# Will this change to a Trainium2 kernel pass its check?

The kernel runs 3 model parts in a row (vith, stable3, phimoe) on the 8 cores of one Trainium2 chip. It is written with Tile and Bass and kept as a source tree under src/, which a build step joins into one file. The check builds it, runs it in the instruction-level simulator with the race detector on, and compares the outputs with a reference. The source before the change passes.

## The change

~~~diff
--- a/src/common/consts.py
+++ b/src/common/consts.py
@@ -1,4 +1,4 @@
-from src.common.types import AX, BF, EPS, F32, NEG, OP
+from src.common.types import AX, BF, EPS, F32, I32, NEG, ONE, OP
 COLS = {"g_a": (0, 10), "b_a": (10, 10), "g_m": (20, 10), "b_m": (30, 10), "b_up": (40, 5), "g_s": (45, 20), "b_s": (65, 20), "g_p": (85, 16), "b_p": (101, 16)}
 TENSORS = {
     "eye": (0, (128, 128), BF, 0, 8),
@@ -24,7 +24,9 @@
     pool.affine_select(t.eye[:], t.zero[:], pattern=[[-1, 128]], compare_op=OP.not_equal, fill=1.0, base=0, channel_multiplier=1).then_inc(s.cst, 1)
     pool.affine_select(t.low[:], t.zero[:], pattern=[[-1, 128]], compare_op=OP.is_ge, fill=NEG, base=0, channel_multiplier=1)
     pool.affine_select(t.lowT[:], t.zero[:], pattern=[[1, 128]], compare_op=OP.is_ge, fill=NEG, base=0, channel_multiplier=-1)
-    pool.memset(t.qk[:], 1.0).then_inc(s.cst, 1)
+    for heads, pair in ((slice(0, 2), 0), (slice(2, 4), ONE)):
+        pool.memset(t.qk[:, :, heads, 80:82].bitcast(I32), pair)
+    pool.memset(t.qk[:, :, :, 82:].bitcast(I32), 0).then_inc(s.cst, 1)
     pool.affine_select(t.upper[:], t.zero[:], pattern=[[-1, 128]], compare_op=OP.is_ge, fill=1.0, base=0, channel_multiplier=1)
     pool.memset(t.one_all[:], 1.0).then_inc(s.cst, 1)
     dve.memset(t.eps[:, 0:1], EPS)
@@ -33,6 +35,7 @@
     dve.memset(t.sel[:], 0.0)
     dve.memset(t.rows4[:], 0.0)
     dve.memset(t.bcol[:], 0.0)
+    dve.memset(t.bcol_a[:], 0.0)
     dve.memset(t.v[:, :, :, 80:81], 1.0).then_inc(s.cst_d, 1)
 def make_sel(k):
     t, s, dve = k.t, k.s, k.dve
--- a/src/common/sections.py
+++ b/src/common/sections.py
@@ -1,6 +1,6 @@
 TILES = {
     "first": (
-        "eye low lowT one_row sel cols colf eps st mv rcp upper one_all zero b_qkv row_qkv hT xn w_raw w_qkv xs qk v "
+        "eye low lowT one_row sel cols colf eps st mv rcp upper one_all zero b_qkv row_qkv bcol_a hT xn w_raw w_qkv xs qk v "
         "qkT P w_o w_up w_down own b_o b_down xo got mix mT h2 h2T x1 all2 hid0 hid1 part0 part1 part2 inbox y0 n1 nT row3 "
         "bcol rows4 angles raw3 w3 tmp3 alln hn w_o3 gates gates_f chosen chosen_b count route pick pick_g back gates_all "
         "chosen_all w_gate0 w_gate1 w_gate1b w_upm cs sn P3a0 P3a1 P3b0 P3b1 part3 qkT3 qk3 v3 mix3 inbox3 mT3 rot turn "
--- a/src/common/sems.py
+++ b/src/common/sems.py
@@ -3,7 +3,7 @@
     "d_full", "d_free",
     "mark",
     "cst", "cst_d",
-    "colf", "wsc", "wsq",
+    "colf", "wsc", "wsv",
     "n_st", "n_ag", "n_sd", "n_rs", "n_xn",
     "rv",
     "cb_a", "cb_d",
--- a/src/common/types.py
+++ b/src/common/types.py
@@ -1,6 +1,7 @@
 from concourse import mybir
 BF, F32 = mybir.dt.bfloat16, mybir.dt.float32
 FN, OP, AX = mybir.ActivationFunctionType, mybir.AluOpType, mybir.AxisListType
+I32, ONE = mybir.dt.int32, 0x3F80
 EPS, SCALE, NEG = 1e-6, 0.111803399, -(2.0**100)
 ALL = [list(range(8))]
 
--- a/src/stable3/attend.py
+++ b/src/stable3/attend.py
@@ -36,5 +36,5 @@
     pe.wait_ge(s.d_free, max(d - 1, 0))
     pieces = [(sums[:, h, :], tile(weights_of(k, i, h // 2), h % 2, j), T.v3[:, j, h, :], j == 0, j == i) for h in range(HEADS) for j in range(i + 1)]
     multiply(k, pieces).then_inc(s.d_full, 1)
-    return weigh(k, d, 2 + i, sums, 4, T.mix3[:, i, :320].rearrange("p (h e) -> p h e", e=80))
+    return weigh(k, d, 4 + i, sums, 4, T.mix3[:, i, :320].rearrange("p (h e) -> p h e", e=80))
 
--- a/src/stable3/qkv.py
+++ b/src/stable3/qkv.py
@@ -1,10 +1,8 @@
-from concourse import mybir
 from src.common.exchange import GAIN
 from src.common.flip import blocks
 from src.common.stream import N
-from src.common.types import OP
+from src.common.types import I32, ONE, OP
 from src.stable3.config import HEADS, KT
-I32, ONE = mybir.dt.int32, 0x3F80
 def order_tokens(k, g):
     s, T = k.s, k.t
     k.pool.wait_ge((s.r_n1, s.r_n2)[g], GAIN)
--- a/src/vith/attend.py
+++ b/src/vith/attend.py
@@ -1,30 +1,36 @@
 from src.common.flip import blocks
 from src.common.softmax import exp_scores, lift, neg_max, weigh
 from src.common.types import AX
-def row_max(k, h, i, d, after_a):
+def queries(n):
+    return n // 2, n % 2, slice(n % 2 * 384, n % 2 * 384 + 384)
+def row_max(k, n, i, d, after_a):
     T, ps = k.t, k.pd[d % 2]
+    h, u, _ = queries(n)
+    i += 3 * u
     k.pe.wait_ge(k.s.a_free, after_a)
-    pieces = [(ps[:, u, :384], T.qkT[:80, h, i * 128 : i * 128 + 128], T.qkT[:80, 2 + h, u * 384 : u * 384 + 384], True, True) for u in range(2)]
+    pieces = [(ps[:, x, :384], T.qkT[:, h, i * 128 : i * 128 + 128], T.qkT[:, 2 + h, x * 384 : x * 384 + 384], True, True) for x in range(2)]
     return neg_max(k, d, pieces, ps[:, :, :384], T.qk[:, i, h, 80:81], AX.XY)
-def lift_half(k, h, u, d, after):
+def lift_part(k, n, d, after):
     T, out = k.t, blocks(k.pd[d % 2], 3, 128)
+    h, u, cols = queries(n)
     rows = [T.qk[:, 3 * u + i, h, :] for i in range(3)]
-    return lift(k, d, after, out, rows, out[:81].rearrange("p i n -> p (i n)"), T.qkT[:81, h, u * 384 : u * 384 + 384])
-def weights(k, h, j, a, after):
+    return lift(k, d, max(after, d - 1), out, rows, out.rearrange("p i n -> p (i n)"), T.qkT[:, h, cols])
+def weights(k, n, j, a, after):
     T, ps = k.t, k.pa[a % 2]
+    h, _, cols = queries(n)
     k.pe.wait_ge(k.s.d_free, after)
-    pieces = [(ps[:, u, :384], T.qkT[:81, 2 + h, j * 128 : j * 128 + 128], T.qkT[:81, h, u * 384 : u * 384 + 384], True, True) for u in range(2)]
-    return exp_scores(k, a, pieces, [(T.P[:, h, j].rearrange("p (u n) -> p u n", u=2), ps[:, :, :384])])
-def values(k, h, js, d, after_a):
+    pieces = [(ps[:, x, :384], T.qkT[:, 2 + h, j * 256 + x * 128 : j * 256 + x * 128 + 128], T.qkT[:, h, cols], True, True) for x in range(2)]
+    return exp_scores(k, a, pieces, [(T.P[:, h, 2 * j : 2 * j + 2, cols], ps[:, :, :384])])
+def values(k, n, d, after_a):
     s, T, pe = k.s, k.t, k.pe
-    sums = k.pd[d % 2][:, 0, :486].rearrange("p (i e) -> p i e", e=81)
+    h, u, _ = queries(n)
+    sums = k.pd[d % 2][:, 0, :243].rearrange("p (i e) -> p i e", e=81)
     pe.wait_ge(s.a_free, after_a)
     pe.wait_ge(s.d_free, max(d - 1, 0))
-    for j in js:
-        for i in range(6):
-            op = pe.matmul(sums[:, i, :], T.P[:, h, j, i * 128 : i * 128 + 128], T.v[:, j, h, :], start=j == 0 and i == 0, stop=j == 5, skip_group_check=True)
-    if js[-1] < 5:
-        return d
+    for j in range(6):
+        for i in range(3):
+            lo = (3 * u + i) * 128
+            op = pe.matmul(sums[:, i, :], T.P[:, h, j, lo : lo + 128], T.v[:, j, h, :], start=j == 0 and i == 0, stop=j == 5, skip_group_check=True)
     op.then_inc(s.d_full, 1)
-    return weigh(k, d, h, sums, 6, T.mix[:, :, h * 80 : h * 80 + 80])
+    return weigh(k, d, n, sums, 3, T.mix[:, 3 * u : 3 * u + 3, h * 80 : h * 80 + 80])
 
--- a/src/vith/load.py
+++ b/src/vith/load.py
@@ -12,18 +12,22 @@
         load(k, f"x{i}", t.xs[:, i], I["vith_x"][i * 128 : i * 128 + 128, :])
     def w(n):
         load(k, f"w_{n}", t.w_raw[:, "qkv".index(n)], I[f"vith_w_{n}"].rearrange("(p j) n -> p j n", p=128))
+    def b(n):
+        row(k, f"b_{n}", t.b_qkv[:, "qkv".index(n)], I[f"vith_b_{n}"])
     x(0)
     x(1)
     column(k, "g_a", I["vith_g_a"])
     column(k, "b_a", I["vith_b_a"])
-    for n in "kv":
-        w(n)
-    for n in "kv":
-        row(k, f"b_{n}", t.b_qkv[:, "qkv".index(n)], I[f"vith_b_{n}"])
-    for i in range(2, 6):
-        x(i)
-    row(k, "b_q", t.b_qkv[:, 0], I["vith_b_q"])
     w("q")
+    w("k")
+    b("q")
+    b("k")
+    x(2)
+    x(3)
+    w("v")
+    b("v")
+    x(4)
+    x(5)
 def second(k):
     t, I = k.t, k.ins
     k.pid = k.sp.partition_id()
--- a/src/vith/order.py
+++ b/src/vith/order.py
@@ -17,83 +17,70 @@
     stable3_load.early(k)
     load.third(k)
     consts.make(k)
-    warm.start(k, 80)
+    warm.start(k, 70)
+    warm.table(k, FN.Exp)
     consts.make_sel(k)
     for t in range(2):
         embed.stats(k, t)
-    for t in range(2):
-        embed.center(k, t, 0)
+    embed.center(k, 0, 0)
+    prep.bias_columns(k)
     prep.to_float(k, 0, 20, N["b_a"], 1)
-    prep.scale_weights(k, k.dve, "kv", range(6), k.s.wsc)
-    prep.scale_weights(k, k.act, "kv", range(6, 10), k.s.wsc)
+    prep.scale_weights(k, k.dve, "qk", range(6), k.s.wsc)
+    prep.scale_weights(k, k.act, "qk", range(6, 10), k.s.wsc)
     exchange.hello(k)
+    embed.center(k, 1, 0)
+    embed.stats(k, 2)
     a = d = 0
-    flipped, held = [], []
+    flipped, rows = [], []
     for t in range(TILES):
         a = embed.flip_tile(k, t, a)
         flipped.append(a)
-        if 0 < t < 5:
+        if t == 0:
+            a = bias = prep.bias_row(k, "qk", a)
+        if t + 3 < TILES:
+            embed.stats(k, t + 3)
+        if 0 < t < TILES - 1:
             embed.center(k, t + 1, flipped[t - 1])
-        if t == 4:
-            prep.scale_weights(k, k.dve, "q", range(10), k.s.wsq)
-        if t in (0, 4):
-            part = "q" if t else "kv"
-            d = prep.bias_row(k, part, d)
-            prep.bias_row_out(k, part, d - 1)
+        if t >= 2:
+            a = qkv.columns(k, t - 2, a, rows[t - 2])
         if t >= 1:
-            a = qkv.project(k, "kv", t - 1, a, flipped[t - 1])
-            held.append(a)
-        if t + 2 < 6:
-            embed.stats(k, t + 2)
-        if t >= 2:
-            a = qkv.columns(k, "kv", t - 2, a, held[t - 2])
+            a = qkv.project(k, "qk", t - 1, a, max(bias, flipped[t - 1]))
+            rows.append(a)
+        if t == 1:
+            prep.scale_weights(k, k.act, "v", range(10), k.s.wsv)
+        if t == 2:
+            a = prep.bias_row(k, "v", a)
+        if t >= 3:
+            a = qkv.project(k, "v", t - 3, a, a)
     out_proj.add_bias(k)
-    a = qkv.project(k, "kv", 5, a, flipped[5])
-    held.append(a)
-    a = qkv.columns(k, "kv", 4, a, held[4])
-    a = qkv.project(k, "q", 0, a, 0)
-    a = qkv.columns(k, "kv", 5, a, held[5])
+    a = qkv.columns(k, 4, a, rows[4])
+    a = qkv.project(k, "qk", 5, a, flipped[5])
+    a = qkv.project(k, "v", 3, a, 0)
+    a = qkv.columns(k, 5, a, a - 1)
     return a, d
-MAXIMA = {1: [(0, 0)], 2: [(0, 1)], 3: [(0, 2), (1, 0)], 4: [(0, 3), (1, 1)], 5: [(0, 4)]}
 def attention(k, a, d):
-    cols = []
-    for t in range(TILES):
-        rows = a if t else a - 1
-        if t < 5:
-            a = qkv.project(k, "q", t + 1, a, 0)
-        a = qkv.columns(k, "q", t, a, rows)
-        cols.append(a)
-        for h, i in MAXIMA.get(t, []):
-            d = attend.row_max(k, h, i, d, cols[t - 1])
-        if t == 4:
-            d = attend.lift_half(k, 0, 0, d, d - 1)
-    warm.table(k, FN.Exp)
-    d = attend.row_max(k, 0, 5, d, a)
-    d = attend.row_max(k, 1, 2, d, a)
-    first = d = attend.lift_half(k, 0, 1, d, d - 1)
-    d = attend.row_max(k, 1, 3, d, a)
-    prep.to_float(k, 20, 45, N["b_down"], 2)
-    weights.bias_columns(k)
-    prep.to_float(k, 45, 117, N["b_p"], 3)
-    for j in range(3):
-        a = attend.weights(k, 0, j, a, first)
-        if j < 2:
-            d = attend.row_max(k, 1, 4 + j, d, a - 1)
-    d = attend.lift_half(k, 1, 0, d, d - 1)
-    a = attend.weights(k, 0, 3, a, first)
-    second = d = attend.lift_half(k, 1, 1, d, d - 1)
-    for j in range(4, 6):
-        a = attend.weights(k, 0, j, a, first)
-    held = a
-    for j in range(6):
-        a = attend.weights(k, 1, j, a, second)
-        if j < 3:
-            d = attend.values(k, 0, (2 * j, 2 * j + 1), d, held)
-        elif j == 3:
-            d = attend.values(k, 1, (0, 1, 2), d, a - 1)
-        else:
-            d = attend.values(k, 1, (j - 1,), d, a - 1)
-    d = attend.values(k, 1, (5,), d, a)
+    cols, sums, held = a, None, None
+    for i in range(3):
+        d = attend.row_max(k, 0, i, d, cols)
+        if i < 2:
+            a = qkv.project(k, "v", 4 + i, a, 0)
+    for n in range(4):
+        scored = d
+        if n < 3:
+            d = attend.row_max(k, n + 1, 0, d, cols)
+        d = lifted = attend.lift_part(k, n, d, scored)
+        if n:
+            d = attend.values(k, n - 1, d, held)
+        for j in range(3):
+            a = attend.weights(k, n, j, a, lifted)
+            if n < 3 and j < 2:
+                d = attend.row_max(k, n + 1, j + 1, d, cols)
+        held = a
+        if n == 2:
+            prep.to_float(k, 20, 45, N["b_down"], 2)
+            weights.bias_columns(k)
+            prep.to_float(k, 45, 117, N["b_p"], 3)
+    d = attend.values(k, 3, d, held)
     return a, d
 def owner(k, a, d):
     out_proj.send_mix(k, d)
--- a/src/vith/out_proj.py
+++ b/src/vith/out_proj.py
@@ -8,7 +8,6 @@
     for n in ("b_o", *(f"own{i}" for i in range(6))):
         pool.wait_ge(s.ld[N[n] % 16], 16 * (N[n] // 16 + 1))
     pool.wait_ge(s.n_xn, 6)
-    pool.wait_ge(s.wsq, 1)
     pool.tensor_tensor(T.xo[:], T.own[:], T.b_o[:], OP.add).then_inc(s.xo, 1)
 def send_mix(k, after_d):
     k.pool.wait_ge(k.s.hello, GAIN)
--- a/src/vith/plan.py
+++ b/src/vith/plan.py
@@ -1,7 +1,8 @@
 from src.common.types import BF, F32
 TENSORS = {
     "b_qkv": (2848, (1, 3, 160), BF, 0, 0),
-    "row_qkv": (3808, (1, 3, 160), BF, 0, 0),
+    "row_qkv": (3808, (128, 3, 160), BF, 0, 0),
+    "bcol_a": (4768, (128, 10, 32), BF, 0, 0),
     "hT": (16384, (128, 10, 768), BF, 0, 0),
     "xn": (31744, (128, 2, 1280), BF, 0, 0),
     "w_raw": (44544, (128, 3, 10, 160), BF, 0, 0),
@@ -35,7 +36,7 @@
     "n1": (186496, (96, 1280), BF, 3, 5),
     "nT": (189056, (128, 2, 10, 32), BF, 3, 6),
 }
-FIRST = ["x0", "x1", "g_a", "b_a", "w_k", "w_v", "b_k", "b_v", "x2", "x3", "x4", "x5", "b_q", "w_q"]
+FIRST = ["x0", "x1", "g_a", "b_a", "w_q", "w_k", "b_q", "b_k", "x2", "x3", "w_v", "b_v", "x4", "x5"]
 SECOND = [f"own{t}" for t in range(6)] + ["g_m", "b_m", "b_up", "b_o", "b_down"]
 W_O = ["w_o0", "w_o1"]
 THIRD = ["w_up", "w_down"]
--- a/src/vith/prep.py
+++ b/src/vith/prep.py
@@ -1,7 +1,7 @@
 from src.common.consts import COLS, col
 from src.common.stream import N
 from src.common.types import FN, OP
-PARTS = {"q": slice(0, 1), "kv": slice(1, 3)}
+PARTS = {"qk": slice(0, 2), "v": slice(2, 3)}
 def to_float(k, lo, hi, last, count):
     for i in range(max(last - 15, 0), last + 1):
         k.dve.wait_ge(k.s.ld[i % 16], 16 * (i // 16 + 1))
@@ -17,21 +17,22 @@
         else:
             op = eng.tensor_scalar(out, raw, col(k, "g_a", j), None, OP.mult)
     op.then_inc(sem, 1)
-def bias_row(k, part, d):
-    s, t, pe = k.s, k.t, k.pe
-    out = k.pd[d % 2][:1, 0, : 160 * len(part)]
-    for n in ("b_a", *(f"w_{n}" for n in part)):
-        pe.wait_ge(s.ld[N[n] % 16], 16 * (N[n] // 16 + 1))
-    pe.wait_ge(s.d_free, max(d - 1, 0))
+def bias_columns(k):
+    lo = COLS["b_a"][0]
+    k.dve.tensor_copy(k.t.bcol_a[:, :, 0], k.t.cols[:, lo : lo + 10])
+def bias_row(k, part, a):
+    s, t, pe, act, slot = k.s, k.t, k.pe, k.act, k.pa[a % 2]
+    n = 160 * len(part)
+    for x in (*(f"w_{x}" for x in part), *(f"b_{x}" for x in part)):
+        pe.wait_ge(s.ld[N[x] % 16], 16 * (N[x] // 16 + 1))
+    pe.wait_ge(s.colf, 1)
+    pe.wait_ge(s.a_free, max(a - 1, 0))
     for j in range(10):
-        op = pe.matmul(out, t.cols[:, COLS["b_a"][0] + j : COLS["b_a"][0] + j + 1], t.w_raw[:, PARTS[part], j], start=j == 0, stop=j == 9)
-    op.then_inc(s.d_full, 1)
-    return d + 1
-def bias_row_out(k, part, d):
-    s, dve = k.s, k.dve
-    for n in part:
-        dve.wait_ge(s.ld[N[f"b_{n}"] % 16], 16 * (N[f"b_{n}"] // 16 + 1))
-    dve.wait_ge(s.d_full, d + 1)
-    out, b = (x[:, PARTS[part]].rearrange("p s n -> p (s n)") for x in (k.t.row_qkv, k.t.b_qkv))
-    dve.tensor_tensor(out, k.pd[d % 2][:1, 0, : 160 * len(part)], b, OP.add).then_inc(s.d_free, 1)
+        rows = slice(32 * (j % 4), 32 * (j % 4) + 32)
+        pe.matmul(slot[rows, 0, :n], t.bcol_a[:, j, :], t.w_raw[:, PARTS[part], j], start=j < 4, stop=j > 5 and j != 8)
+    b = t.b_qkv[:, PARTS[part]].rearrange("p s n -> p (s n)")
+    pe.matmul(slot[:32, 0, :n], t.eye[:1, :32], b, start=False, stop=True).then_inc(s.a_full, 1)
+    act.wait_ge(s.a_full, a + 1)
+    act.copy(t.row_qkv[:, PARTS[part]].rearrange("p s n -> p (s n)"), slot[:, 0, :n]).then_inc(s.a_free, 1)
+    return a + 1
 
--- a/src/vith/qkv.py
+++ b/src/vith/qkv.py
@@ -5,29 +5,23 @@
     s, T, pe, act = k.s, k.t, k.pe, k.act
     out = k.pa[a % 2][:, 0, : 160 * len(part)]
     pe.wait_ge(s.a_free, max(a - 1, after_a))
-    pe.wait_ge(s.wsc if part == "kv" else s.wsq, 2 if part == "kv" else 1)
+    pe.wait_ge(s.wsc if part == "qk" else s.wsv, 2 if part == "qk" else 1)
     for j in range(KT):
         pe.matmul(out, T.hT[:, j, t * 128 : t * 128 + 128], T.w_qkv[:, PARTS[part], j], start=j == 0, stop=False)
-    pe.wait_ge(s.d_free, 1 if part == "kv" else 2)
-    pe.matmul(out, T.one_row[:], T.row_qkv[:, PARTS[part]].rearrange("p s n -> p (s n)"), start=False, stop=True).then_inc(s.a_full, 1)
+    pe.matmul(out, T.rows4[:], T.row_qkv[:, PARTS[part]].rearrange("p s n -> p (s n)"), start=False, stop=True).then_inc(s.a_full, 1)
     act.wait_ge(s.cst, 3)
     act.wait_ge(s.a_full, a + 1)
     heads = out.rearrange("p (h e) -> p h e", e=80)
-    if part == "kv":
-        act.copy(T.qk[:, t, 2:, :80], heads[:, :2])
-        act.copy(T.v[:, t, :, :80], heads[:, 2:]).then_inc(s.a_free, 1)
-    else:
-        act.copy(T.qk[:, t, :2, :80], heads).then_inc(s.a_free, 1)
+    act.copy(T.qk[:, t, :, :80] if part == "qk" else T.v[:, t, :, :80], heads).then_inc(s.a_free, 1)
     return a + 1
-def columns(k, part, t, a, after_a):
+def columns(k, t, a, after_a):
     s, T = k.s, k.t
-    h0 = 2 if part == "kv" else 0
-    out = blocks(k.pa[a % 2], 2, 128)
+    out = blocks(k.pa[a % 2], 4, 128)
     k.pe.wait_ge(s.a_free, max(a - 1, after_a))
-    for i in range(2):
-        op = k.pe.transpose(out[:, i, :], T.qk[:, t, h0 + i, :], T.eye[:])
+    for i in range(4):
+        op = k.pe.transpose(out[:, i, :], T.qk[:, t, i, :], T.eye[:])
     op.then_inc(s.a_full, 1)
     k.act.wait_ge(s.a_full, a + 1)
-    k.act.copy(T.qkT[:81, h0 : h0 + 2, t * 128 : t * 128 + 128], out[:81]).then_inc(s.a_free, 1)
+    k.act.copy(T.qkT[:, :, t * 128 : t * 128 + 128], out).then_inc(s.a_free, 1)
     return a + 1
 
~~~

## Review

The diff rewrites the call order in src/vith/order.py, including warm.start(k, 70) and warm.table(k, FN.Exp). What does the unchanged order file hold around these calls, and which calls come before the QKV phase?

~~~text
$ cat -n src/vith/order.py | sed -n '1,60p'
1	from src.common import consts, exchange, warm
2	from src.common.stream import N
3	from src.common.types import FN
4	from src.phimoe import load as phimoe_load
5	from src.phimoe import route
6	from src.stable3 import load as stable3_load
7	from src.stable3 import qkv as qkv3
8	from src.stable3 import weights
9	from src.vith import attend, embed, finish, load, mlp, norm2, out_proj, prep, qkv
10	from src.vith.config import GROUPS, HID, TILES
11	def front(k):
12	    load.first(k)
13	    load.second(k)
14	    stable3_load.small(k)
15	    phimoe_load.early(k)
16	    load.output(k)
17	    stable3_load.early(k)
18	    load.third(k)
19	    consts.make(k)
20	    warm.start(k, 80)
21	    consts.make_sel(k)
22	    for t in range(2):
23	        embed.stats(k, t)
24	    for t in range(2):
25	        embed.center(k, t, 0)
26	    prep.to_float(k, 0, 20, N["b_a"], 1)
27	    prep.scale_weights(k, k.dve, "kv", range(6), k.s.wsc)
28	    prep.scale_weights(k, k.act, "kv", range(6, 10), k.s.wsc)
29	    exchange.hello(k)
30	    a = d = 0
31	    flipped, held = [], []
32	    for t in range(TILES):
33	        a = embed.flip_tile(k, t, a)
34	        flipped.append(a)
35	        if 0 < t < 5:
36	            embed.center(k, t + 1, flipped[t - 1])
37	        if t == 4:
38	            prep.scale_weights(k, k.dve, "q", range(10), k.s.wsq)
39	        if t in (0, 4):
40	            part = "q" if t else "kv"
41	            d = prep.bias_row(k, part, d)
42	            prep.bias_row_out(k, part, d - 1)
43	        if t >= 1:
44	            a = qkv.project(k, "kv", t - 1, a, flipped[t - 1])
45	            held.append(a)
46	        if t + 2 < 6:
47	            embed.stats(k, t + 2)
48	        if t >= 2:
49	            a = qkv.columns(k, "kv", t - 2, a, held[t - 2])
50	    out_proj.add_bias(k)
51	    a = qkv.project(k, "kv", 5, a, flipped[5])
52	    held.append(a)
53	    a = qkv.columns(k, "kv", 4, a, held[4])
54	    a = qkv.project(k, "q", 0, a, 0)
55	    a = qkv.columns(k, "kv", 5, a, held[5])
56	    return a, d
57	MAXIMA = {1: [(0, 0)], 2: [(0, 1)], 3: [(0, 2), (1, 0)], 4: [(0, 3), (1, 1)], 5: [(0, 4)]}
58	def attention(k, a, d):
59	    cols = []
60	    for t in range(TILES):
~~~

The lines show consts.make at line 19, warm.start(k, 80) at line 20 and embed.stats at lines 22 and 23 before the QKV phase. The diff now calls warm.table right after warm.start. What PSUM banks and tiles does src/common/warm.py, imported at line 1, touch, and does its work wait on or increment a semaphore?

~~~text
$ cat -n src/common/warm.py | sed -n '1,40p'
1	def start(k, count):
2	    k.pe.wait_ge(k.s.cst, 2)
3	    k.pe.wait_ge(k.s.cst_d, 1)
4	    for _ in range(count):
5	        k.pe.matmul(k.pd[1][:, 0, :128], k.t.eye[:], k.t.eye[:], start=True, stop=True)
6	def keep_d(k, d, data, count):
7	    k.pe.wait_ge(k.s.d_free, max(d - 1, 0))
8	    for _ in range(count):
9	        k.pe.matmul(k.pd[d % 2][:, 0, :], k.t.eye[:], data, start=True, stop=True)
10	def table(k, fn):
11	    k.act.activation(k.t.mv[:, 0, 7:8], k.t.eps[:, 0:1], fn)
~~~

warm.start waits for cst 2 and cst_d 1 on the tensor engine and writes pd[1]. warm.table, at lines 10 and 11, reads eps and writes mv column 7 on the act engine with no wait of its own. The diff context shows eps memset on the dve queue in src/common/consts.py. What does consts.make set or wait for, and does the act queue wait there for the eps write?

~~~text
$ cat -n src/common/consts.py | sed -n '1,60p'
1	from src.common.types import AX, BF, EPS, F32, NEG, OP
2	COLS = {"g_a": (0, 10), "b_a": (10, 10), "g_m": (20, 10), "b_m": (30, 10), "b_up": (40, 5), "g_s": (45, 20), "b_s": (65, 20), "g_p": (85, 16), "b_p": (101, 16)}
3	TENSORS = {
4	    "eye": (0, (128, 128), BF, 0, 8),
5	    "low": (256, (128, 128), BF, 0, 8),
6	    "lowT": (512, (128, 128), BF, 0, 8),
7	    "one_row": (768, (1, 128), BF, 0, 8),
8	    "rows4": (13760, (128, 128), BF, 0, 8),
9	    "sel": (1024, (128, 2, 32), BF, 0, 8),
10	    "cols": (1152, (128, 117), BF, 0, 8),
11	    "colf": (1408, (128, 117), F32, 0, 8),
12	    "eps": (1888, (128, 2), F32, 0, 8),
13	    "st": (1920, (128, 3, 4, 6), F32, 0, 8),
14	    "mv": (2208, (128, 3, 8), F32, 0, 8),
15	    "rcp": (2304, (128, 2, 8), F32, 0, 8),
16	    "upper": (7840, (128, 128), BF, 0, 8),
17	    "one_all": (8096, (128, 128), BF, 0, 8),
18	    "zero": (8384, (128, 128), F32, 0, 0),
19	}
20	def make(k):
21	    t, s, dve, pool = k.t, k.s, k.dve, k.pool
22	    pool.memset(t.zero[:], 0.0).then_inc(s.cst, 1)
23	    pool.wait_ge(s.cst, 1)
24	    pool.affine_select(t.eye[:], t.zero[:], pattern=[[-1, 128]], compare_op=OP.not_equal, fill=1.0, base=0, channel_multiplier=1).then_inc(s.cst, 1)
25	    pool.affine_select(t.low[:], t.zero[:], pattern=[[-1, 128]], compare_op=OP.is_ge, fill=NEG, base=0, channel_multiplier=1)
26	    pool.affine_select(t.lowT[:], t.zero[:], pattern=[[1, 128]], compare_op=OP.is_ge, fill=NEG, base=0, channel_multiplier=-1)
27	    pool.memset(t.qk[:], 1.0).then_inc(s.cst, 1)
28	    pool.affine_select(t.upper[:], t.zero[:], pattern=[[-1, 128]], compare_op=OP.is_ge, fill=1.0, base=0, channel_multiplier=1)
29	    pool.memset(t.one_all[:], 1.0).then_inc(s.cst, 1)
30	    dve.memset(t.eps[:, 0:1], EPS)
31	    dve.memset(t.eps[:, 1:2], -0.5)
32	    dve.memset(t.one_row[:], 1.0)
33	    dve.memset(t.sel[:], 0.0)
34	    dve.memset(t.rows4[:], 0.0)
35	    dve.memset(t.bcol[:], 0.0)
36	    dve.memset(t.v[:, :, :, 80:81], 1.0).then_inc(s.cst_d, 1)
37	def make_sel(k):
38	    t, s, dve = k.t, k.s, k.dve
39	    dve.wait_ge(s.cst, 2)
40	    dve.wait_ge(s.cst_d, 1)
41	    for c in range(4):
42	        dve.memset(t.rows4[32 * c : 32 * c + 1, :], 1.0)
43	    with k.nc.allow_low_precision("sums of 0 and 1"):
44	        for i in range(2):
45	            op = dve.tensor_reduce(t.sel[:, i, i * 16 : i * 16 + 16], t.eye[:].rearrange("p (r q) -> p q r", q=16), AX.X, OP.add)
46	    op.then_inc(s.cst_d, 1)
47	def col(k, name, j, rows=slice(0, 128)):
48	    return k.t.colf[rows, COLS[name][0] + j : COLS[name][0] + j + 1]
~~~

warm.table has no wait of its own and writes mv column 7, and the diff places it ahead of embed.stats and embed.center. Which engine runs the stats, flip and center work, and what do they wait for, in the file embed imported at line 9 of src/vith/order.py?

~~~text
$ cat -n src/vith/embed.py | sed -n '1,70p'
1	from src.common import norm
2	from src.common.flip import blocks, flip
3	from src.common.stream import N
4	ROWS = slice(0, 128)
5	def stats(k, t):
6	    n = N[f"x{t}"]
7	    k.dve.wait_ge(k.s.ld[n % 16], 16 * (n // 16 + 1))
8	    norm.root(k, t, ROWS, norm.part(k, t, k.t.xs[:, t], ROWS, 1280, range(4)))
9	def center(k, t, after_a):
10	    k.dve.wait_ge(k.s.a_full, after_a)
11	    norm.center(k, t, k.t.xs[:, t], ROWS, k.t.xn[:, t % 2])
12	def flip_tile(k, t, a):
13	    s, pe, act = k.s, k.pe, k.act
14	    pe.wait_ge(s.n_xn, t + 1)
15	    pe.wait_ge(s.a_free, max(a - 1, 0))
16	    slot = k.pa[a % 2]
17	    for u in range(2):
18	        op = flip(k, blocks(slot[:, u : u + 1], 5, 128), k.t.xn[:, t % 2], ROWS, range(5 * u, 5 * u + 5), 10)
19	    op.then_inc(s.a_full, 1)
20	    act.wait_ge(s.a_full, a + 1)
21	    for u in range(2):
22	        op = act.copy(k.t.hT[:, 5 * u : 5 * u + 5, t * 128 : t * 128 + 128], blocks(slot[:, u : u + 1], 5, 128))
23	    op.then_inc(s.a_free, 1)
24	    return a + 1
~~~

eps is written on dve at line 30 of src/common/consts.py, and lines 20 to 36 hold no wait on the act queue; embed's act work waits only at line 20. Hazard one: warm.table may read eps before that write. Other hazards: mv column 7, rows4 and bcol_a guards, bias rows in PSUM, the rcp index of weigh, memory of the new tiles, a_free counts, wsv. Does any act wait precede warm.table?

~~~text
$ grep -rnE 'act\.wait_ge|cst_d|mv\[|\.eps\[|k\.act\b|warm\.|nc\.scalar' src
src/stable3/order.py:38:        warm.table(k, FN.Exp)
src/stable3/order.py:59:        k.act.wait_ge(k.s.t_p0, 2 * SENT)
src/stable3/finish.py:4:    s, T, pe, act, rows, slot = k.s, k.t, k.pe, k.act, slice(32 + 32 * g, 64 + 32 * g), k.pa[a % 2]
src/stable3/finish.py:11:    act.wait_ge(s.a_full, a + 1)
src/stable3/weights.py:5:    s, T, act, dve = k.s, k.t, k.act, k.dve
src/stable3/weights.py:7:        act.wait_ge(s.colf, 3)
src/stable3/weights.py:9:            act.wait_ge(s.ld[N[n] % 16], 16 * (N[n] // 16 + 1))
src/stable3/weights.py:12:    act.wait_ge(s.cb_d, max(j - 1, 0))
src/stable3/weights.py:23:    s, T, pe, act, slot = k.s, k.t, k.pe, k.act, k.pa[a % 2]
src/stable3/weights.py:33:    act.wait_ge(s.a_full, a + 1)
src/stable3/out_proj.py:12:    k.act.wait_ge(s.a_full, a + 1)
src/stable3/out_proj.py:13:    k.act.copy(T.mT3[:, i % 2], out).then_inc(s.a_free, 1)
src/stable3/out_proj.py:17:    eng, free, full, ps = ((k.act, s.a_free, s.a_full, k.pa), (k.dve, s.d_free, s.d_full, k.pd))[c % 2]
src/stable3/out_proj.py:34:    (eng.copy if eng is k.act else eng.tensor_copy)(out, ps[:, :, :320]).then_inc(free, 1)
src/stable3/qkv.py:27:    pool.memset(T.qk3[:, :, :, 82:].bitcast(I32), 0).then_inc(k.s.cst_d, 1)
src/stable3/qkv.py:29:    s, T, pe, act = k.s, k.t, k.pe, k.act
src/stable3/qkv.py:44:    act.wait_ge(s.cst_d, 3)
src/stable3/qkv.py:45:    act.wait_ge(s.a_full, n + 1)
src/stable3/qkv.py:50:        act.wait_ge(s.rp, 2 * max(t - 1, 0))
src/stable3/qkv.py:59:    dve.wait_ge(s.cst_d, 3)
src/stable3/qkv.py:75:    k.act.wait_ge(s.a_full, a + 1)
src/stable3/qkv.py:76:    k.act.copy(T.qkT3[:, :, t * 128 : t * 128 + 128], out).then_inc(s.a_free, 1)
src/common/norm.py:9:    st, mv = k.t.st[rows, n % 3], k.t.mv[rows, n % 3]
src/common/norm.py:12:    dve.bn_aggr(mv[:, 0:2], st[:]).then_inc(s.n_ag, 1)
src/common/norm.py:14:    mv = k.t.mv[:, n % 3]
src/common/norm.py:15:    k.pool.tensor_tensor(mv[:, 3:4], mv[:, 1:2], k.t.eps[:, 0:1], OP.add).then_inc(s.n_sd, 1)
src/common/norm.py:17:    k.pool.tensor_tensor(mv[:, 2:3], mv[:, 3:4], k.t.eps[:, 1:2], OP.pow).then_inc(s.n_rs, 1)
src/common/norm.py:19:    mv = k.t.mv[rows, n % 3]
src/common/norm.py:21:    k.dve.tensor_scalar(out, x, mv[:, 0:1], mv[:, 2:3], OP.subtract, OP.mult).then_inc(k.s.n_xn, 1)
src/common/warm.py:3:    k.pe.wait_ge(k.s.cst_d, 1)
src/common/warm.py:11:    k.act.activation(k.t.mv[:, 0, 7:8], k.t.eps[:, 0:1], fn)
src/common/consts.py:30:    dve.memset(t.eps[:, 0:1], EPS)
src/common/consts.py:31:    dve.memset(t.eps[:, 1:2], -0.5)
src/common/consts.py:36:    dve.memset(t.v[:, :, :, 80:81], 1.0).then_inc(s.cst_d, 1)
src/common/consts.py:40:    dve.wait_ge(s.cst_d, 1)
src/common/consts.py:46:    op.then_inc(s.cst_d, 1)
src/common/sems.py:5:    "cst", "cst_d",
src/common/softmax.py:26:    k.act.wait_ge(s.a_full, a + 1)
src/common/softmax.py:28:        op = k.act.activation(out, scores, FN.Exp, scale=SCALE)
src/common/kernel.py:8:    k.pe, k.act, k.dve, k.pool, k.sp = nc.tensor, nc.scalar, nc.vector, nc.gpsimd, nc.sync
(72 lines in all)
~~~

The list is cut at 40 of 72 lines, so it leaves the act question open. The shown lines give act as nc.scalar at src/common/kernel.py:8, and the only cst_d waits shown are by pe, dve and the later stable3 code; norm.py writes mv columns 0 to 3. Which files of src/vith hold an act wait, and does any loader there called before line 20 of src/vith/order.py put a wait on act?

~~~text
$ grep -rnE 'act\.wait_ge|act = |k\.act\b|eng\.wait_ge|nc\.scalar|wait_ge\(s\.cst|barrier' src/vith
src/vith/norm2.py:28:    k.act.wait_ge(s.colf, 2)
src/vith/norm2.py:29:    k.act.wait_ge(s.a_full, a + 1)
src/vith/norm2.py:34:            op = k.act.activation(T.h2T[:, :, j], ps, FN.Identity, scale=col(k, "g_m", j), bias=col(k, "b_m", j))
src/vith/mlp.py:21:    k.act.wait_ge(s.a_full, a + 1)
src/vith/mlp.py:22:    k.act.activation(hidden(k, g)[:, f, :], ps, FN.Gelu_apprx_tanh, bias=col(k, "b_up", f)).then_inc(s.a_free, 1)
src/vith/mlp.py:32:        eng, free, full, n, ring = ((k.act, s.a_free, s.a_full, a, k.pa), (k.dve, s.d_free, s.d_full, d, k.pd))[c]
src/vith/mlp.py:42:        eng.wait_ge(full, n + 1)
src/vith/mlp.py:44:            eng.wait_ge(sent, SENT * (m // 3))
src/vith/mlp.py:46:        (eng.copy if eng is k.act else eng.tensor_copy)(out, ps[:, :, :320]).then_inc(free, 1)
src/vith/order.py:28:    prep.scale_weights(k, k.act, "kv", range(6, 10), k.s.wsc)
src/vith/finish.py:10:    k.pe.wait_ge(s.cst_d, 2)
src/vith/out_proj.py:26:    k.act.wait_ge(s.a_full, a + 1)
src/vith/out_proj.py:27:    k.act.copy(T.mT[:, :5], halves[0]).then_inc(s.a_free, 1)
src/vith/embed.py:13:    s, pe, act = k.s, k.pe, k.act
src/vith/embed.py:20:    act.wait_ge(s.a_full, a + 1)
src/vith/qkv.py:5:    s, T, pe, act = k.s, k.t, k.pe, k.act
src/vith/qkv.py:13:    act.wait_ge(s.cst, 3)
src/vith/qkv.py:14:    act.wait_ge(s.a_full, a + 1)
src/vith/qkv.py:30:    k.act.wait_ge(s.a_full, a + 1)
src/vith/qkv.py:31:    k.act.copy(T.qkT[:81, h0 : h0 + 2, t * 128 : t * 128 + 128], out[:81]).then_inc(s.a_free, 1)
src/vith/prep.py:11:        eng.wait_ge(k.s.ld[N[f"w_{n}"] % 16], 16 * (N[f"w_{n}"] // 16 + 1))
src/vith/prep.py:12:    eng.wait_ge(k.s.colf, 1)
src/vith/prep.py:15:        if eng is k.act:
~~~

Hazard one turns on what stands ahead on the act queue. How does the function load named in the diff of src/vith/load.py issue its transfers, and on which queue and with which waits, in src/common?

~~~text
$ grep -rnE 'act\b|\.sp\b|def |wait_ge|barrier' src/common/stream.py
7:def load(k, name, dst, src, window=16, **how):
10:        k.sp.wait_ge(k.s.ld[(n - window) % 16], 16 * ((n - window) // 16 + 1))
11:    k.sp.dma_start(out=dst, in_=src, **how).then_inc(k.s.ld[n % 16], 16)
~~~

src/common/stream.py:10 and 11 place the wait and the transfer on sp, so load adds no act wait. The vith act waits lie in embed, qkv, prep, norm2, mlp and out_proj, none in load. src/common/kernel.py:8 sets the engines. Does that file put a barrier or a wait ahead of the engines' first instruction?

~~~text
$ cat -n src/common/kernel.py | sed -n '1,60p'
1	from contextlib import ExitStack
2	from types import SimpleNamespace
3	from src.common import arena
4	from src.common.sems import NAMES
5	def open_kernel(tc, ins, outs):
6	    nc = tc.nc
7	    k = SimpleNamespace(tc=tc, nc=nc, ins=ins, outs=outs, close=ExitStack())
8	    k.pe, k.act, k.dve, k.pool, k.sp = nc.tensor, nc.scalar, nc.vector, nc.gpsimd, nc.sync
9	    k.s = SimpleNamespace(**{n: tc.alloc_semaphore(n) for n in NAMES})
10	    k.s.ld = [tc.alloc_semaphore(f"ld{i}") for i in range(16)]
11	    arena.place(k)
12	    return k
~~~

front at src/vith/order.py:11 is the start of the queue order only if nothing runs before it. Where is front called, and what precedes it?

~~~text
$ grep -rnE 'front\(|\.early\(|def (early|small|output|third)|all_engine|barrier|tile_critical|Kernel\(|TileContext|kernel\(|make\(' src
src/main.py:12:def tile_stack_vith_stable3_phimoe_kernel(tc, ins, outs):
src/main.py:13:    run(open_kernel(tc, ins, outs))
src/stable3/load.py:3:def small(k):
src/stable3/load.py:10:def early(k):
src/schedule.py:24:    with tc.tile_critical(name="first", done=done):
src/schedule.py:25:        a, d = vith.front(k)
src/schedule.py:32:    tc.no_sync_barrier()
src/schedule.py:36:    with tc.tile_critical(name="second", done=done):
src/common/consts.py:20:def make(k):
src/common/exchange.py:6:    k.pool.remote_sem_update_broadcast(k.s.hello, k.s.t_cr, bir_kernel_barrier=ALL)
src/common/kernel.py:5:def open_kernel(tc, ins, outs):
src/vith/order.py:11:def front(k):
src/vith/order.py:15:    phimoe_load.early(k)
src/vith/order.py:17:    stable3_load.early(k)
src/vith/order.py:19:    consts.make(k)
src/vith/load.py:37:def output(k):
src/vith/load.py:41:def third(k):
src/phimoe/order.py:19:def output(k, a, d, y2):
src/phimoe/load.py:8:def early(k):
~~~

kernel.py:5 to 12 has no engine wait, and front is called at src/schedule.py:25 inside the critical section opened at line 24, with consts.make and both early loaders inside it. What do the lines ahead of it in src/schedule.py put on the engines?

~~~text
$ cat -n src/schedule.py | sed -n '1,50p'
1	from src.common.exchange import PAIR_GAIN, SENT
2	from src.common.sections import finished, marked
3	from src.common.types import BF
4	from src.phimoe import further
5	from src.phimoe import order as phimoe
6	from src.stable3 import order as stable3
7	from src.vith import order as vith
8	def settle(k):
9	    s, pool = k.s, k.pool
10	    vith_sends = (s.t_mix, 1), (s.t_h2, 3), (s.t_n, 2), (s.t_p0, 2), (s.t_p1, 2), (s.t_p2, 2)
11	    other_sends = (s.t_q0, 4), (s.t_q1, 4), (s.t_h, 1), (s.t_m, 1), (s.t_y, 9), (s.t_cr, 3), (s.hello, 1)
12	    for sem, n in vith_sends + other_sends:
13	        pool.wait_ge(sem, SENT * n)
14	def store(k, out, src):
15	    k.nc.sync.dma_start(out=out, in_=src, cond=k.pid == 0)
16	def store_rows(k, out, rows, c):
17	    store(k, *(x.rearrange("(a b c) n -> b a (c n)", b=16, c=c) for x in (out, rows[:, :])))
18	def run(k):
19	    tc, nc, s, outs = k.tc, k.nc, k.s, k.outs
20	    y0 = nc.dram_tensor("y0_all", [768, 1280], BF, addr_space="Shared")
21	    y1 = [nc.dram_tensor(f"y1_{g}", [256, 2560], BF, addr_space="Shared") for g in range(2)]
22	    y2 = [nc.dram_tensor(f"y2_{i}", [128, 2048], BF, addr_space="Shared") for i in range(2)]
23	    done = {(s.r_y00, PAIR_GAIN): [y0[:, :]], (s.r_y01, PAIR_GAIN): [y0[:, :]]}
24	    with tc.tile_critical(name="first", done=done):
25	        a, d = vith.front(k)
26	        a, d = vith.attention(k, a, d)
27	        a, d = vith.owner(k, a, d)
28	        a, d = vith.mlp_groups(k, a, d)
29	        a, d = stable3.first(k, a, d, y0)
30	        done |= marked(k, "first")
31	    store_rows(k, outs[0], y0, 4)
32	    tc.no_sync_barrier()
33	    done = {(s.r_y10, PAIR_GAIN): [y1[0][:, :]], (s.r_y11, PAIR_GAIN): [y1[1][:, :]]}
34	    done |= {(s.t_m, SENT): [y1[1][:, :]]}
35	    done |= {(s.r_y20, PAIR_GAIN): [y2[0][:, :]], (s.r_y21, PAIR_GAIN): [y2[1][:, :]]}
36	    with tc.tile_critical(name="second", done=done):
37	        a, d = stable3.second(k, a, d, y1[0])
38	        k.sp.wait_ge(s.t_q1, 4 * SENT)
39	        a, d = phimoe.first_pass(k, a, d, y1[1])
40	        a, d = phimoe.output(k, a, d, y2)
41	        settle(k)
42	        done |= finished(k, "second", a, d)
43	    for g in range(2):
44	        store_rows(k, outs[1][256 * g : 256 * g + 256, :], y1[g], 2)
45	    for i in range(2):
46	        store_rows(k, outs[2][128 * i : 128 * i + 128, :], y2[i], 2)
47	    (count,) = nc.values_load_multi_w_load_instructions(
48	        k.t.count[0:1, 0:1], min_val=0, max_val=256, skip_runtime_bounds_check_because="a count of 256 tokens", bass_reorder=False
49	    )[1]
50	    further.passes(k, count, y2, outs[2])
~~~

The grep left the layout of tiles open, which bears on the eps bytes and on row_qkv and bcol_a; the weigh call of the diff uses an index into rcp, of shape (128, 2, 8) at consts.py:15. Which rcp slot does weigh take, and what do weigh, lift and neg_max wait for in src/common/softmax.py?

~~~text
$ cat -n src/common/softmax.py | sed -n '1,50p'
1	from src.common.types import FN, OP, SCALE
2	def multiply(k, pieces):
3	    for out, lhsT, rhs, start, stop in pieces:
4	        op = k.pe.matmul(out, lhsT, rhs, start=start, stop=stop)
5	    return op
6	def neg_max(k, d, pieces, scores, out, axis):
7	    s = k.s
8	    k.pe.wait_ge(s.d_free, max(d - 1, 0))
9	    multiply(k, pieces).then_inc(s.d_full, 1)
10	    k.dve.wait_ge(s.d_full, d + 1)
11	    k.dve.tensor_reduce(out, scores, axis, OP.max, negate=True).then_inc(s.d_free, 1)
12	    return d + 1
13	def lift(k, d, after, blocks, sources, moved, out):
14	    s = k.s
15	    k.pe.wait_ge(s.d_free, after)
16	    for i, src in enumerate(sources):
17	        op = k.pe.transpose(blocks[:, i, :], src, k.t.eye[:])
18	    op.then_inc(s.d_full, 1)
19	    k.dve.wait_ge(s.d_full, d + 1)
20	    k.dve.tensor_copy(out, moved).then_inc(s.d_free, 1)
21	    return d + 1
22	def exp_scores(k, a, pieces, moves):
23	    s = k.s
24	    k.pe.wait_ge(s.a_free, max(a - 1, 0))
25	    multiply(k, pieces).then_inc(s.a_full, 1)
26	    k.act.wait_ge(s.a_full, a + 1)
27	    for out, scores in moves:
28	        op = k.act.activation(out, scores, FN.Exp, scale=SCALE)
29	    op.then_inc(s.a_free, 1)
30	    return a + 1
31	def weigh(k, d, n, sums, count, out):
32	    s, dve = k.s, k.dve
33	    r = k.t.rcp[:, n % 2, :count]
34	    dve.wait_ge(s.d_full, d + 1)
35	    dve.reciprocal(r, sums[:, :, 80]).then_inc(s.rv, 1)
36	    dve.wait_ge(s.rv, n + 1)
37	    dve.tensor_tensor(out, sums[:, :, :80], r.unsqueeze(2).to_broadcast([128, count, 80]), OP.mult).then_inc(s.d_free, 1)
38	    return d + 1
~~~

weigh takes rcp slot n mod 2 and waits rv n+1 (lines 33 to 36), so n 0 to 3 in vith and the diff's 4+i in stable3 meet a continuing rv count. In schedule.py nothing runs on act before line 25. Hazard one depends on the complete list of act waits. Over the whole of src/, does any act or generic eng wait lie in a function called before the new warm.table?

~~~text
$ grep -rnE 'act\.wait_ge|eng\.wait_ge|nc\.scalar|engines|for eng' src
src/stable3/order.py:59:        k.act.wait_ge(k.s.t_p0, 2 * SENT)
src/stable3/finish.py:11:    act.wait_ge(s.a_full, a + 1)
src/stable3/weights.py:7:        act.wait_ge(s.colf, 3)
src/stable3/weights.py:9:            act.wait_ge(s.ld[N[n] % 16], 16 * (N[n] // 16 + 1))
src/stable3/weights.py:12:    act.wait_ge(s.cb_d, max(j - 1, 0))
src/stable3/weights.py:33:    act.wait_ge(s.a_full, a + 1)
src/stable3/out_proj.py:12:    k.act.wait_ge(s.a_full, a + 1)
src/stable3/out_proj.py:30:    eng.wait_ge(full, n + 1)
src/stable3/out_proj.py:32:        eng.wait_ge(sent, 2 * SENT)
src/stable3/qkv.py:44:    act.wait_ge(s.cst_d, 3)
src/stable3/qkv.py:45:    act.wait_ge(s.a_full, n + 1)
src/stable3/qkv.py:50:        act.wait_ge(s.rp, 2 * max(t - 1, 0))
src/stable3/qkv.py:75:    k.act.wait_ge(s.a_full, a + 1)
src/common/softmax.py:26:    k.act.wait_ge(s.a_full, a + 1)
src/common/kernel.py:8:    k.pe, k.act, k.dve, k.pool, k.sp = nc.tensor, nc.scalar, nc.vector, nc.gpsimd, nc.sync
src/vith/norm2.py:28:    k.act.wait_ge(s.colf, 2)
src/vith/norm2.py:29:    k.act.wait_ge(s.a_full, a + 1)
src/vith/mlp.py:21:    k.act.wait_ge(s.a_full, a + 1)
src/vith/mlp.py:42:        eng.wait_ge(full, n + 1)
src/vith/mlp.py:44:            eng.wait_ge(sent, SENT * (m // 3))
src/vith/out_proj.py:26:    k.act.wait_ge(s.a_full, a + 1)
src/vith/embed.py:20:    act.wait_ge(s.a_full, a + 1)
src/vith/qkv.py:13:    act.wait_ge(s.cst, 3)
src/vith/qkv.py:14:    act.wait_ge(s.a_full, a + 1)
src/vith/qkv.py:30:    k.act.wait_ge(s.a_full, a + 1)
src/vith/prep.py:11:        eng.wait_ge(k.s.ld[N[f"w_{n}"] % 16], 16 * (N[f"w_{n}"] // 16 + 1))
src/vith/prep.py:12:    eng.wait_ge(k.s.colf, 1)
src/phimoe/experts.py:70:        eng.wait_ge(full, n + 1)
src/phimoe/experts.py:84:    act.wait_ge(s.a_full, a + 1)
src/phimoe/experts.py:109:        eng.wait_ge(full, n + 1)
~~~

The grep over src/ lists 30 lines; none is an act wait in a loader, in consts.make or in warm.start, so no act wait precedes the new warm.table in front. It therefore reads eps unordered with the dve memset. Still open: the arena placement of bcol_a and the larger row_qkv. Does the check report the eps access as a race?

## Verdict

1. The change calls warm.table(k, FN.Exp) in front, right after warm.start. Before, it stood in attention, after act work that waited on a_full (embed.py:20, qkv.py:14).
2. warm.py:11 reads eps column 0 on act and has no wait. consts.py:30 writes that column on dve; the increment of cst_d that follows it is at consts.py:36. The waits on cst_d 1 are on pe (warm.py:3) and dve (consts.py:40), and neither orders act.
3. schedule.py:24-25 enters front without earlier act work, stream.py:10-11 uses sp, and the grep over src/ shows no act wait in the loaders or consts.make. The first act waits come later, in prep.scale_weights (prep.py:11-12). The read and the write are unordered: this hazard fires. A read of unwritten eps is the other possible report; a race is more likely.
4. mv column 7: norm.py:9-21 uses columns 0 to 3, so there is no clash in the lines read.
5. rows4 and bcol_a: the rows 0, 32, 64 and 96 of rows4 are one (consts.py:42), matching four partial rows; dve order puts make_sel before center, whose n_xn embed.py:14 awaits on pe.
6. weigh: rcp slot n mod 2 and rv n+1 (softmax.py:33-36) stay consistent with n 0 to 3, then 4+i.
7. Open: arena placement of bcol_a and row_qkv, whose code was not read; weighed as less likely to fail.

Forecast: data race.

## The check

~~~text
tile_stack_vith_stable3_phimoe.py: 45 modules, 1686 lines
E   concourse.bass_interp.WorkerRaceCondition: Worker process crashed during simulation: 1 (exit code 1), 2 (exit code 1), 3 (exit code 1), 4 (exit code 1), 5 (exit code 1), 6 (exit code 1), 7 (exit code 1), 8 (exit code 1)
E   Worker 1 raised bass_rust.RaceCondition: Single-core race (core 0)
E   READ(timed_kernel/eps_102) without proper synchronization with prior op WRITE(timed_kernel/eps_102) which is DVE instruction #1, but this READ is only synchronized with DVE instructions through #0.
E   Prior Instruction I-295 : DVE Memset out=[dt.float32@timed_kernel/eps_102_set:[[2, 128], [1, 1]]] mode=Const constant=897988541  layer=timed_kernel
E   Current Instruction I-375 : ACT Activation out=[dt.float32@timed_kernel/mv_104_set+7:[[24, 128], [1, 1]]] in=[dt.float32@timed_kernel/eps_102_set:[[2, 128], [1, 1]], 0, 1, 0] func=ActivationFunctionType.Exp  layer=timed_kernel
E   Prior WRITE AP: PhysicalAccessPattern(ap=[[2, 128], [1, 1]], offset=0, dtype=dt.float32, dynamic_ap_info=None, memref='timed_kernel/eps_102', memsetref='timed_kernel/eps_102_set', shape_register=None, bass_ap=None)
E   Current READ AP: PhysicalAccessPattern(ap=[[2, 128], [1, 1]], offset=0, dtype=dt.float32, dynamic_ap_info=None, memref='timed_kernel/eps_102', memsetref='timed_kernel/eps_102_set', shape_register=None, bass_ap=None)
E   Shadow view of prior WRITE:5
E   Shadow view of current READ:5
E   Prior Instruction Traceback:
E     File "test_sim_stack_vith_stable3_phimoe.py", line 1161, in test_tile_stack_vith_stable3_phimoe
E       _rtest()
E     File "test_sim_stack_vith_stable3_phimoe.py", line 867, in test_tile_stack_vith_stable3_phimoe
E       _ret = tile_stack_vith_stable3_phimoe_kernel(tc, ins, outs)
E     File "src/main.py:13, in tile_stack_vith_stable3_phimoe_kernel
E       schedule__run(common_kernel__open_kernel(tc, ins, outs))
E     File "src/schedule.py:25, in schedule__run
E       a, d = vith_order__front(k)
E     File "src/vith/order.py:19, in vith_order__front
E       common_consts__make(k)
E     File "src/common/consts.py:32, in common_consts__make
E       dve.memset(t.eps[:, 0:1], common_types__EPS)
E   Current Instruction Traceback:
E     File "test_sim_stack_vith_stable3_phimoe.py", line 1161, in test_tile_stack_vith_stable3_phimoe
E       _rtest()
E     File "test_sim_stack_vith_stable3_phimoe.py", line 867, in test_tile_stack_vith_stable3_phimoe
E       _ret = tile_stack_vith_stable3_phimoe_kernel(tc, ins, outs)
E     File "src/main.py:13, in tile_stack_vith_stable3_phimoe_kernel
E       schedule__run(common_kernel__open_kernel(tc, ins, outs))
E     File "src/schedule.py:25, in schedule__run
E       a, d = vith_order__front(k)
E     File "src/vith/order.py:21, in vith_order__front
E       common_warm__table(k, common_types__FN.Exp)
E     File "src/common/warm.py:11, in common_warm__table
E       k.act.activation(k.t.mv[:, 0, 7:8], k.t.eps[:, 0:1], fn)
E   caused by RuntimeError: in instruction I-375: OpDebugInfo(OpDebugInfoData { op_name: None, tensorizer_id: None, filename: Some("tile_stack_vith_stable3_phimoe.py"), lineno: Some(582), bass_funcname: Some("common_warm__table"), kernel_name: Some("test_tile_stack_vith_stable3_phimoe:timed_kernel"), 
E   (The other workers' errors are in this exception's `raised`, and on stderr.)
1 failed
~~~

## Finding the cause

The race detector names the act read of eps against the dve memset. consts.py:36 before the change increments cst_d after that memset on dve, and warm.py:3 already waits for it on pe. Does the same wait on act ahead of warm.table let the changed kernel pass?

The message names a single-core race: the ACT Activation of warm.table (src/common/warm.py:11, called at src/vith/order.py:21) reads eps, written by the DVE Memset at src/common/consts.py:32, and act is synchronized with DVE only through instruction 0, while the memset is instruction 1. Before the change, warm.table was called in attention, after act copies that waited for a_full from pe, which itself had waited for dve. The change moved the call into front behind warm.start. The cst_d wait in warm.start holds pe, not act, and no act wait stands ahead of the call. The dve increment of cst_d after the setup memsets is the signal that orders the read.

~~~diff
--- a/src/vith/order.py
+++ b/src/vith/order.py
@@ -18,6 +18,7 @@
     load.third(k)
     consts.make(k)
     warm.start(k, 70)
+    k.act.wait_ge(k.s.cst_d, 1)
     warm.table(k, FN.Exp)
     consts.make_sel(k)
     for t in range(2):
~~~

The eps race should disappear, because act then waits for the dve increment that follows the eps memset. The kernel likely passes. The remaining risk is a second fault hidden behind the first, in the placement of bcol_a or row_qkv, which was not read.

~~~text
tile_stack_vith_stable3_phimoe.py: 45 modules, 1687 lines
E   concourse.bass_interp.WorkerRaceCondition: Worker process crashed during simulation: 1 (exit code 1), 2 (exit code 1), 3 (exit code 1), 4 (exit code 1), 5 (exit code 1), 6 (exit code 1), 7 (exit code 1), 8 (exit code 1)
E   Worker 1 raised bass_rust.RaceCondition: Single-core race (core 0)
E   READ(timed_kernel/cols_100) without proper synchronization with prior op WRITE(timed_kernel/cols_100) that updates ld3 to 16, but this READ only waited on ld3 >= 0. The prior op is SDMA packets on HWDGE queue of SP (qSPDynamicHW) engines 0,1,2,3,4,5,6,7,8,9,10,11,12,13,14,15 (#3 on engine 0).
E   Prior Instruction I-208 :  SP DMACopy out=[dt.bfloat16@timed_kernel/cols_100_set+10:[[117, 128], [1, 10]]] in=[dt.bfloat16@vith_b_a_set:[[10, 128], [1, 10]]] queue=qSPDynamicHW mode=Copy oob_is_err=True cce_op=AluOpType.bypass single_packet=False ant_dge_precooked=True  update:S[ld3]+=16 layer=timed_kernel
E   Current Instruction I-410 : DVE TensorCopy out=[dt.bfloat16@timed_kernel/bcol_a_111_set:[[320, 128], [32, 10]]] in=[dt.bfloat16@timed_kernel/cols_100_set+10:[[117, 128], [1, 10]]]  layer=timed_kernel
E   Prior WRITE AP: PhysicalAccessPattern(ap=[[117, 128], [1, 10]], offset=10, dtype=dt.bfloat16, dynamic_ap_info=None, memref='timed_kernel/cols_100', memsetref='timed_kernel/cols_100_set', shape_register=None, bass_ap=None)
E   Current READ AP: PhysicalAccessPattern(ap=[[117, 128], [1, 10]], offset=10, dtype=dt.bfloat16, dynamic_ap_info=None, memref='timed_kernel/cols_100', memsetref='timed_kernel/cols_100_set', shape_register=None, bass_ap=None)
E   Shadow view of prior WRITE:17
E   Shadow view of current READ:17
E   Prior Instruction Traceback:
E     File "test_sim_stack_vith_stable3_phimoe.py", line 1161, in test_tile_stack_vith_stable3_phimoe
E       _rtest()
E     File "test_sim_stack_vith_stable3_phimoe.py", line 867, in test_tile_stack_vith_stable3_phimoe
E       _ret = tile_stack_vith_stable3_phimoe_kernel(tc, ins, outs)
E     File "src/main.py:13, in tile_stack_vith_stable3_phimoe_kernel
E       schedule__run(common_kernel__open_kernel(tc, ins, outs))
E     File "src/schedule.py:25, in schedule__run
E       a, d = vith_order__front(k)
E     File "src/vith/order.py:12, in vith_order__front
E       vith_load__first(k)
E     File "src/vith/load.py:20, in vith_load__first
E       vith_load__column(k, "b_a", I["vith_b_a"])
E     File "src/vith/load.py:6, in vith_load__column
E       common_stream__load(k, name, k.t.cols[:, lo : lo + n], src.rearrange("(p j) -> p j", p=128))
E     File "src/common/stream.py:11, in common_stream__load
E       k.sp.dma_start(out=dst, in_=src, **how).then_inc(k.s.ld[n % 16], 16)
E   Current Instruction Traceback:
E     File "test_sim_stack_vith_stable3_phimoe.py", line 1161, in test_tile_stack_vith_stable3_phimoe
E       _rtest()
E     File "test_sim_stack_vith_stable3_phimoe.py", line 867, in test_tile_stack_vith_stable3_phimoe
E       _ret = tile_stack_vith_stable3_phimoe_kernel(tc, ins, outs)
E     File "src/main.py:13, in tile_stack_vith_stable3_phimoe_kernel
E       schedule__run(common_kernel__open_kernel(tc, ins, outs))
E     File "src/schedule.py:25, in schedule__run
E       a, d = vith_order__front(k)
E     File "src/vith/order.py:27, in vith_order__front
E       vith_prep__bias_columns(k)
E     File "src/vith/prep.py:22, in vith_prep__bias_columns
E       k.dve.tensor_copy(k.t.bcol_a[:, :, 0], k.t.cols[:, lo : lo + 10])
E   caused by RuntimeError: in instruction I-410: OpDebugInfo(OpDebugInfoData { op_name: None, tensorizer_id: None, filename: Some("tile_stack_vith_stable3_phimoe.py"), lineno: Some(1324), bass_funcname: Some("vith_prep__bias_columns"), kernel_name: Some("test_tile_stack_vith_stable3_phimoe:timed_kernel"), 
E   (The other workers' errors are in this exception's `raised`, and on stderr.)
1 failed
~~~

The eps race no longer shows, and the detector now names the DVE read of cols b_a in bias_columns at src/vith/prep.py:22 against the load of b_a. The diff calls it before to_float. Which waits does to_float give, and where is colf incremented relative to the copy, in src/vith/prep.py?

~~~text
$ cat -n src/vith/prep.py | sed -n '1,45p'
1	from src.common.consts import COLS, col
2	from src.common.stream import N
3	from src.common.types import FN, OP
4	PARTS = {"qk": slice(0, 2), "v": slice(2, 3)}
5	def to_float(k, lo, hi, last, count):
6	    for i in range(max(last - 15, 0), last + 1):
7	        k.dve.wait_ge(k.s.ld[i % 16], 16 * (i // 16 + 1))
8	    k.dve.tensor_copy(k.t.colf[:, lo:hi], k.t.cols[:, lo:hi]).then_inc(k.s.colf, 1)
9	def scale_weights(k, eng, part, js, sem):
10	    for n in part:
11	        eng.wait_ge(k.s.ld[N[f"w_{n}"] % 16], 16 * (N[f"w_{n}"] // 16 + 1))
12	    eng.wait_ge(k.s.colf, 1)
13	    for j in js:
14	        out, raw = (x[:, PARTS[part], j] for x in (k.t.w_qkv, k.t.w_raw))
15	        if eng is k.act:
16	            op = eng.activation(out, raw, FN.Copy, scale=col(k, "g_a", j))
17	        else:
18	            op = eng.tensor_scalar(out, raw, col(k, "g_a", j), None, OP.mult)
19	    op.then_inc(sem, 1)
20	def bias_columns(k):
21	    lo = COLS["b_a"][0]
22	    k.dve.tensor_copy(k.t.bcol_a[:, :, 0], k.t.cols[:, lo : lo + 10])
23	def bias_row(k, part, a):
24	    s, t, pe, act, slot = k.s, k.t, k.pe, k.act, k.pa[a % 2]
25	    n = 160 * len(part)
26	    for x in (*(f"w_{x}" for x in part), *(f"b_{x}" for x in part)):
27	        pe.wait_ge(s.ld[N[x] % 16], 16 * (N[x] // 16 + 1))
28	    pe.wait_ge(s.colf, 1)
29	    pe.wait_ge(s.a_free, max(a - 1, 0))
30	    for j in range(10):
31	        rows = slice(32 * (j % 4), 32 * (j % 4) + 32)
32	        pe.matmul(slot[rows, 0, :n], t.bcol_a[:, j, :], t.w_raw[:, PARTS[part], j], start=j < 4, stop=j > 5 and j != 8)
33	    b = t.b_qkv[:, PARTS[part]].rearrange("p s n -> p (s n)")
34	    pe.matmul(slot[:32, 0, :n], t.eye[:1, :32], b, start=False, stop=True).then_inc(s.a_full, 1)
35	    act.wait_ge(s.a_full, a + 1)
36	    act.copy(t.row_qkv[:, PARTS[part]].rearrange("p s n -> p (s n)"), slot[:, 0, :n]).then_inc(s.a_free, 1)
37	    return a + 1
~~~

The earlier verdict left the placement of bcol_a and row_qkv open, and the diff also drops the wsq wait before xo is written. Which offsets and phases do the vith tiles have in src/vith/plan.py, and does any of them meet bcol_a or row_qkv?

~~~text
$ cat -n src/vith/plan.py | sed -n '1,50p'
1	from src.common.types import BF, F32
2	TENSORS = {
3	    "b_qkv": (2848, (1, 3, 160), BF, 0, 0),
4	    "row_qkv": (3808, (128, 3, 160), BF, 0, 0),
5	    "bcol_a": (4768, (128, 10, 32), BF, 0, 0),
6	    "hT": (16384, (128, 10, 768), BF, 0, 0),
7	    "xn": (31744, (128, 2, 1280), BF, 0, 0),
8	    "w_raw": (44544, (128, 3, 10, 160), BF, 0, 0),
9	    "w_qkv": (54144, (128, 3, 10, 160), BF, 0, 0),
10	    "xs": (190336, (128, 6, 1280), BF, 0, 0),
11	    "qk": (36864, (128, 6, 4, 128), BF, 0, 1),
12	    "v": (63744, (128, 6, 2, 81), BF, 0, 1),
13	    "qkT": (65696, (128, 4, 768), BF, 0, 1),
14	    "P": (16384, (128, 2, 6, 768), BF, 1, 1),
15	    "w_o": (75776, (128, 10, 1280), BF, 0, 2),
16	    "w_up": (139776, (128, 10, 640), BF, 0, 4),
17	    "w_down": (152576, (128, 5, 1280), BF, 0, 5),
18	    "own": (165376, (96, 1280), BF, 0, 2),
19	    "b_o": (205696, (96, 1280), BF, 0, 2),
20	    "b_down": (208256, (96, 1280), BF, 0, 3),
21	    "xo": (190336, (96, 1280), F32, 1, 2),
22	    "got": (167936, (96, 8, 160), BF, 1, 2),
23	    "mix": (170496, (128, 6, 160), BF, 1, 2),
24	    "mT": (172416, (128, 10, 96), BF, 2, 2),
25	    "h2": (174336, (96, 1280), BF, 2, 2),
26	    "h2T": (176896, (128, 3, 10, 2, 16), BF, 2, 4),
27	    "x1": (178816, (96, 1280), F32, 2, 6),
28	    "all2": (16384, (128, 3, 8, 10, 2, 16), BF, 2, 4),
29	    "hid0": (50944, (128, 5, 256), BF, 3, 5),
30	    "hid1": (53504, (128, 5, 256), BF, 3, 4),
31	    "part0": (56064, (128, 1280), BF, 3, 4),
32	    "part1": (58624, (128, 1280), BF, 3, 6),
33	    "part2": (61184, (128, 1280), BF, 3, 6),
34	    "inbox": (64256, (128, 2, 2, 1280), BF, 3, 6),
35	    "y0": (183936, (96, 1280), BF, 3, 8),
36	    "n1": (186496, (96, 1280), BF, 3, 5),
37	    "nT": (189056, (128, 2, 10, 32), BF, 3, 6),
38	}
39	FIRST = ["x0", "x1", "g_a", "b_a", "w_q", "w_k", "b_q", "b_k", "x2", "x3", "w_v", "b_v", "x4", "x5"]
40	SECOND = [f"own{t}" for t in range(6)] + ["g_m", "b_m", "b_up", "b_o", "b_down"]
41	W_O = ["w_o0", "w_o1"]
42	THIRD = ["w_up", "w_down"]
~~~

Tile offsets outside vith are needed too, since the diff enlarges row_qkv to 128 partitions and adds bcol_a at 4768. Which tensors of the stable3 plan start below offset 16384, and in which phases?

~~~text
$ grep -rnE '^ +"[A-Za-z0-9_]+": \([0-9]{4,5}, ' src/stable3/plan.py
3:    "row3": (9856, (128, 2, 480), BF, 2, 7),
4:    "bcol": (11776, (128, 20, 32), BF, 0, 2),
5:    "cs": (15616, (128, 4, 20), BF, 0, 7),
6:    "sn": (15776, (128, 4, 20), BF, 0, 7),
7:    "angles": (15936, (128, 2, 4, 10), BF, 0, 7),
9:    "w3": (31744, (128, 10, 3, 320), BF, 2, 7),
13:    "w_o3": (16384, (128, 3, 2560), BF, 5, 7),
14:    "P3a0": (53504, (128, 2, 384), BF, 5, 7),
15:    "P3a1": (55040, (128, 2, 384), BF, 5, 7),
16:    "P3b0": (56576, (128, 2, 512), BF, 5, 7),
23:    "y1b": (20480, (96, 2560), BF, 8, 9),
24:    "mix3": (4768, (128, 4, 384), BF, 4, 7),
28:    "turn": (2848, (128, 2, 8, 20), F32, 5, 7),
~~~

to_float (prep.py:5 to 8) waits for every ld up to b_a and then increments colf; bias_columns has no wait; bias_row waits colf 1 at line 28. In the printed plans bcol_a (4768 to 5408, from 10*32*2 bytes) meets only mix3, which begins at phase 4. The diff renames wsq and shifts weigh indices from 2 to 4. Which other users of wsq, weigh, rv and warm.table exist in src/?

~~~text
$ grep -rnE 'wsq|wsv|weigh\(|s\.rv\b|bcol_a|warm\.table|row_qkv|one_row|s\.wsc' src
src/stable3/order.py:38:        warm.table(k, FN.Exp)
src/stable3/attend.py:39:    return weigh(k, d, 4 + i, sums, 4, T.mix3[:, i, :320].rearrange("p (h e) -> p h e", e=80))
src/common/sections.py:3:        "eye low lowT one_row sel cols colf eps st mv rcp upper one_all zero b_qkv row_qkv bcol_a hT xn w_raw w_qkv xs qk v "
src/common/consts.py:7:    "one_row": (768, (1, 128), BF, 0, 8),
src/common/consts.py:34:    dve.memset(t.one_row[:], 1.0)
src/common/consts.py:38:    dve.memset(t.bcol_a[:], 0.0)
src/common/sems.py:6:    "colf", "wsc", "wsv",
src/common/softmax.py:31:def weigh(k, d, n, sums, count, out):
src/common/softmax.py:35:    dve.reciprocal(r, sums[:, :, 80]).then_inc(s.rv, 1)
src/common/softmax.py:36:    dve.wait_ge(s.rv, n + 1)
src/vith/order.py:22:    warm.table(k, FN.Exp)
src/vith/order.py:29:    prep.scale_weights(k, k.dve, "qk", range(6), k.s.wsc)
src/vith/order.py:30:    prep.scale_weights(k, k.act, "qk", range(6, 10), k.s.wsc)
src/vith/order.py:51:            prep.scale_weights(k, k.act, "v", range(10), k.s.wsv)
src/vith/order.py:104:    warm.table(k, FN.Gelu_apprx_tanh)
src/vith/plan.py:4:    "row_qkv": (3808, (128, 3, 160), BF, 0, 0),
src/vith/plan.py:5:    "bcol_a": (4768, (128, 10, 32), BF, 0, 0),
src/vith/attend.py:35:    return weigh(k, d, n, sums, 3, T.mix[:, 3 * u : 3 * u + 3, h * 80 : h * 80 + 80])
src/vith/qkv.py:8:    pe.wait_ge(s.wsc if part == "qk" else s.wsv, 2 if part == "qk" else 1)
src/vith/qkv.py:11:    pe.matmul(out, T.rows4[:], T.row_qkv[:, PARTS[part]].rearrange("p s n -> p (s n)"), start=False, stop=True).then_inc(s.a_full, 1)
src/vith/prep.py:22:    k.dve.tensor_copy(k.t.bcol_a[:, :, 0], k.t.cols[:, lo : lo + 10])
src/vith/prep.py:32:        pe.matmul(slot[rows, 0, :n], t.bcol_a[:, j, :], t.w_raw[:, PARTS[part], j], start=j < 4, stop=j > 5 and j != 8)
src/vith/prep.py:36:    act.copy(t.row_qkv[:, PARTS[part]].rearrange("p s n -> p (s n)"), slot[:, 0, :n]).then_inc(s.a_free, 1)
~~~

It is also open whether a tile of the third plan lies in the bytes 3808 to 5408 in the phase of row_qkv and bcol_a. Which tensors in src/phimoe/plan.py have an offset of four or five digits, and in which phases?

~~~text
$ grep -rnE '^ +"[A-Za-z0-9_]+": \([0-9]{4,5}, ' src/phimoe
src/phimoe/plan.py:5:    "gates": (8352, (128, 2, 2), BF, 0, 8),
src/phimoe/plan.py:6:    "gates_all": (8896, (128, 2, 16), BF, 0, 8),
src/phimoe/plan.py:7:    "chosen_all": (8960, (128, 2, 16), BF, 4, 8),
src/phimoe/plan.py:8:    "gates_f": (11808, (128, 4), F32, 4, 8),
src/phimoe/plan.py:9:    "chosen": (11840, (128, 4), F32, 4, 8),
src/phimoe/plan.py:10:    "chosen_b": (11872, (128, 4), BF, 4, 8),
src/phimoe/plan.py:11:    "count": (11904, (128, 1), mybir.dt.int32, 4, 8),
src/phimoe/plan.py:12:    "route": (11936, (128, 72), F32, 4, 8),
src/phimoe/plan.py:13:    "pick": (12224, (128, 2, 128), BF, 4, 8),
src/phimoe/plan.py:14:    "pick_g": (12736, (128, 2, 128), BF, 4, 8),
src/phimoe/plan.py:15:    "back": (13248, (128, 256), BF, 4, 8),
src/phimoe/plan.py:16:    "w_gate0": (75776, (128, 16, 448), BF, 3, 8),
src/phimoe/plan.py:17:    "w_gate1": (90112, (128, 12, 448), BF, 3, 8),
src/phimoe/plan.py:20:    "w_dn_b": (62720, (128, 3, 2048), BF, 7, 8),
src/phimoe/plan.py:21:    "w_dn_a": (31744, (128, 4, 2048), BF, 8, 8),
src/phimoe/plan.py:22:    "h": (58624, (64, 2048), BF, 7, 7),
src/phimoe/plan.py:24:    "hid_rows": (4768, (128, 512), BF, 8, 8),
src/phimoe/plan.py:25:    "sg": (48128, (128, 448), F32, 8, 8),
src/phimoe/plan.py:26:    "hid4": (29696, (128, 4, 128), BF, 8, 8),
src/phimoe/plan.py:27:    "hxT": (25600, (128, 16, 128), BF, 8, 8),
src/phimoe/plan.py:28:    "yx": (53504, (128, 2048), BF, 8, 9),
src/phimoe/plan.py:29:    "backs0": (50944, (128, 8, 128), BF, 6, 9),
~~~

The grep shows weigh called at vith/attend.py:35 and stable3/attend.py:39, no wsq left, and one user of wsv on each side. The printed plan entries show no phase 0 tile of stable3 or phimoe in bytes 3808 to 5408. What stays is the missing load wait ahead of bias_columns. Does that wait let the kernel pass?

The message names the DVE TensorCopy of bias_columns (src/vith/prep.py:22), which reads cols from column 10, against the b_a transfer that raises ld3 to 16; DVE has waited only for ld3 at 0 or more. The load order in plan.py:39 gives x0, x1, g_a and b_a the indices 0 to 3, and stream.py:11 increments ld of the index. Ahead of the copy, dve has waited for the loads of x0 and x1 in embed.stats. The waits up to b_a are in to_float (prep.py:6 and 7), and the change calls bias_columns before it. That order is useful, since colf, incremented in to_float after the copy, is what bias_row awaits on pe (prep.py:28). The copy therefore needs its own wait for b_a.

~~~diff
--- a/src/vith/prep.py
+++ b/src/vith/prep.py
@@ -19,6 +19,7 @@
     op.then_inc(sem, 1)
 def bias_columns(k):
     lo = COLS["b_a"][0]
+    k.dve.wait_ge(k.s.ld[N["b_a"] % 16], 16 * (N["b_a"] // 16 + 1))
     k.dve.tensor_copy(k.t.bcol_a[:, :, 0], k.t.cols[:, lo : lo + 10])
 def bias_row(k, part, a):
     s, t, pe, act, slot = k.s, k.t, k.pe, k.act, k.pa[a % 2]
~~~

The race on cols should disappear, since dve waits until ld3 reaches 16 before the copy, and colf still covers bcol_a for pe. The kernel likely passes; a further fault in later code, hidden so far by the two races, remains possible.

~~~text
tile_stack_vith_stable3_phimoe.py: 45 modules, 1688 lines
Relative error of output 0 in the simulator: 3.503e-03
Relative error of output 1 in the simulator: 5.013e-03
Relative error of output 2 in the simulator: 6.032e-03
1 passed
~~~

The fix was run again with one part left out at a time (lines of the changed kernel):
- src/vith/order.py:21: needed; without it: E   concourse.bass_interp.WorkerRaceCondition: Worker process crashed during simulation: 1 (exit code 1), 2 (exit code 1), 3 (exit code 1), 4 (exit code 1), 5 (exit code 1), 6 (exit code 1), 7 (exit c
- src/vith/prep.py:22: needed; without it: E   concourse.bass_interp.WorkerRaceCondition: Worker process crashed during simulation: 1 (exit code 1), 2 (exit code 1), 3 (exit code 1), 4 (exit code 1), 5 (exit code 1), 6 (exit code 1), 7 (exit c

## Why

The change opened two data races in front of src/vith/order.py. warm.table read eps on act with no wait ordering it after the dve memset in src/common/consts.py; the first RaceCondition names this pair. bias_columns in src/vith/prep.py copied b_a from cols on dve before to_float's waits for the loads; the second names this pair, with ld3. With cst_d awaited on act and ld3 on dve the run passed; without either wait a WorkerRaceCondition came back.

The verdict was right. The first try slipped where it placed the remaining risk in the memory of bcol_a or row_qkv: the remaining fault was the missing wait for b_a before the copy.

In these runs a cst_d wait on pe and load waits placed later on dve did not order the early reads of eps and cols, while waits ahead of each read on its own engine's queue did.

Read before the verdict: src/vith/order.py:1-60, src/common/warm.py:1-40, src/common/consts.py:1-60, src/vith/embed.py:1-70, src/common/kernel.py:1-60, src/schedule.py:1-50, src/common/softmax.py:1-50.
